# Will this change to a Trainium2 kernel pass its check?

The kernel runs 3 model parts in a row (unet, mamba780, pythia1b) on the 8 cores of one Trainium2 chip. It is written with Tile and Bass and kept as a source tree under src/, which a build step joins into one file. The check builds it, runs it in the instruction-level simulator with the race detector on, and compares the outputs with a reference. The source before the change passes.

## The change

~~~diff
--- a/src/mamba/ssd.py
+++ b/src/mamba/ssd.py
@@ -4,7 +4,7 @@
 from src.mamba import proj
 from src.mamba.config import ORDER
 LANE = {2: 3, 0: 4, 1: 2}
-INSIDE, BEFORE, DECAY, TURNED = (0, 5, 0), (3, None, 3), (None, (1, 2), (1, 2)), (4, 4, 7)
+INSIDE, BEFORE, DECAY, TURNED = (0, 5, 0), (3, None, 2), (None, (1, 2), (1, 2)), (4, 4, 7)
 def wide(col):
     return col.unsqueeze(2).to_broadcast([128, 6, 64])
 def heads(ap):
@@ -29,6 +29,17 @@
     g.tensor_tensor(heads(m["vdt"][:, b]), heads(m["vT"][:, b]), wide(m["dt"][:, b]), ALU.mult).then_inc(s.pool)
     proj.skip(kit, b, slice(0, 384), 0, 6)
     return n._replace(pool=n.pool + 2)
+def decays(kit, n, i):
+    s, b = kit.s, ORDER[i]
+    kit.nc.tensor.wait_ge(s.act, n.act)
+    kit.nc.tensor.wait_ge(s.dve, n.dve)
+    proj.decays(kit, DECAY[i], b)
+    kit.nc.scalar.wait_ge(s.dve, n.dve)
+    proj.fades(kit, n, b, (1, 2), DECAY[i])
+    return n._replace(pe=n.pe + 2, act=n.act + 6)
+def links(kit, n, i, act):
+    proj.links(kit, ORDER[i], i % 2, act - 6)
+    return n._replace(dve=n.dve + 6)
 def quadratic(kit, n, i, values_at, links_at):
     nc, m, s = kit.nc, kit.m, kit.s
     pe, b = nc.tensor, ORDER[i]
@@ -42,11 +53,12 @@
     mm.then_inc(s.pe)
     if b:
         pe.matmul(kit.ps[BEFORE[i]][:, 0:384], m["uS"][:, 4, 128 * b : 128 * b + 128], m["H"][:, b - 1], start=True, stop=True).then_inc(s.pe)
-def gated(kit, n, i, groups):
+    return n._replace(pe=n.pe + (2 if b else 1))
+def gated(kit, n, i, group):
     v, m, s = kit.nc.vector, kit.m, kit.s
     b = ORDER[i]
     inside = kit.ps[INSIDE[i]][:, 0:384]
-    v.wait_ge(s.pe, groups[-1])
+    v.wait_ge(s.pe, group)
     if b:
         v.tensor_tensor(heads(m["t1"]), heads(kit.ps[BEFORE[i]][:, 0:384]), wide(m["elr"][:, b]), ALU.mult).then_inc(s.dve)
         v.wait_ge(s.dve, n.dve + 1)
@@ -56,24 +68,13 @@
     else:
         v.tensor_tensor(m["yb"], inside, m["sz"][:, b], ALU.mult).then_inc(s.dve)
     return n._replace(dve=n.dve + (3 if b else 1))
-def chunk(kit, n, i, values_at):
+def turned(kit, n, i, gated_at):
     nc, m, s = kit.nc, kit.m, kit.s
     pe, v, g, b = nc.tensor, nc.vector, nc.gpsimd, ORDER[i]
-    if i:
-        pe.wait_ge(s.act, n.act)
-        pe.wait_ge(s.dve, n.dve)
-        proj.decays(kit, DECAY[i], b)
-        kit.nc.scalar.wait_ge(s.dve, n.dve)
-        proj.fades(kit, n, b, (1, 2), DECAY[i])
-        proj.links(kit, b, i % 2, n.act)
-        n = n._replace(pe=n.pe + 2, act=n.act + 6, dve=n.dve + 6)
-    quadratic(kit, n, i, values_at, n.dve)
-    groups = [n.pe + 1, n.pe + 2] if b else [n.pe + 1]
-    n = gated(kit, n, i, groups)._replace(pe=groups[-1])
     ys = m["ys"][:, i]
-    nc.scalar.wait_ge(s.dve, n.dve)
+    nc.scalar.wait_ge(s.dve, gated_at)
     nc.scalar.activation(m["t1"], m["yb"], ACT.Square, accum_out=ys[:, 384:386].bitcast(F32)).then_inc(s.act)
-    pe.wait_ge(s.dve, n.dve)
+    pe.wait_ge(s.dve, gated_at)
     ps = kit.psb(TURNED[i])
     for k in range(3):
         mm = pe.transpose(ps[:, 128 * k : 128 * k + 128], m["yb"][:, k::3], m["identb"])
@@ -87,4 +88,11 @@
     g.wait_ge(s.dve, n.dve + 3)
     exchange.send(kit, LANE[b], m[f"Y{b}"].bitcast(F32), ys[:, 0:386].bitcast(F32))
     return n._replace(pe=n.pe + 1, act=n.act + 1, dve=n.dve + 3, sent=n.sent + 16)
+def chunk(kit, n, i, values_at):
+    if i:
+        n = decays(kit, n, i)
+        n = links(kit, n, i, n.act)
+    n = quadratic(kit, n, i, values_at, n.dve)
+    n = gated(kit, n, i, n.pe)
+    return turned(kit, n, i, n.dve)
 
--- a/src/pythia/attn.py
+++ b/src/pythia/attn.py
@@ -58,10 +58,10 @@
         mm = pe.matmul(kit.ps[6][0:32, 256:257], m["prod"][:, e], m["onesf"][:, 0:1], start=e == 0, stop=e == 1)
     mm.then_inc(s.pe)
     return n._replace(pe=n.pe + 1)
-def turn(kit, n):
+def turn(kit, n, scored):
     nc, m, s = kit.nc, kit.m, kit.s
     v = nc.vector
-    v.wait_ge(s.pe, n.pe)
+    v.wait_ge(s.pe, scored)
     v.tensor_copy(m["s32"][:, FIRST:], kit.ps[5][:, FIRST:32]).then_inc(s.dve)
     nc.tensor.wait_ge(s.dve, n.dve + 1)
     nc.tensor.transpose(kit.ps[6][0:32, 0:128], m["s32"], m["identf"]).then_inc(s.pe)
@@ -72,7 +72,7 @@
 def softmax(kit, n):
     nc, m, s = kit.nc, kit.m, kit.s
     v, sx, p = nc.vector, m["sx"], m["pr"][:, 0:129]
-    v.wait_ge(s.dve, n.dve)
+    v.wait_ge(s.dve, n.dve - 1)
     v.tensor_reduce(sx[:, 0:1], m["sall"][:, 0:129], AX.X, ALU.max, negate=True).then_inc(s.dve)
     v.wait_ge(s.dve, n.dve + 1)
     v.tensor_scalar_mul(sx[:, 1:2], sx[:, 0:1], 0.0625).then_inc(s.dve)
--- a/src/pythia/block.py
+++ b/src/pythia/block.py
@@ -1,17 +1,26 @@
 from src.mamba import out, ssd
 from src.pythia import attn, ffn, final, norm
 def project(kit, n):
-    ready = n.dve + 24
-    n = norm.run(kit, n)
+    ready, decayed = n.dve + 24, []
+    def decays(kit, n):
+        decayed.append(ssd.decays(kit, n, 2))
+        return decayed[0]
+    n = norm.run(kit, n, decays)
+    n = ssd.links(kit, n, 2, decayed[0].act)
     n = attn.project(kit, n, ready)
     return ffn.up(kit, n, ready + 16), n
 def attend(kit, n, qkv, values):
     up = n
+    n = ssd.quadratic(kit, n, 2, values, qkv.dve)
+    inside = n.pe
     n = attn.combine(kit, n, qkv.act, qkv.dve)
     combined = n.dve
-    n = ssd.chunk(kit, n, 2, values)
+    n = ssd.gated(kit, n, 2, inside)
+    gated = n.dve
     n = attn.scores(kit, n, combined)
-    n = attn.turn(kit, n)
+    scored = n.pe
+    n = ssd.turned(kit, n, 2, gated)
+    n = attn.turn(kit, n, scored)
     n = ffn.hidden(kit, n, up.act, up.dve)
     hid = n.act - 1
     n = attn.softmax(kit, n)
@@ -19,8 +28,8 @@
     ffn.down(kit, hid)
     n = attn.weighted(kit, n)
     n = attn.values(kit, n, n.dve)
-    mixed = n.dve
+    n = ffn.attended(kit, n, n.dve)
+    n = final.send(kit, n)
     n = out.run(kit, n, 1, 0)
-    n = ffn.attended(kit, n, mixed)
-    return final.run(kit, n)
+    return final.finish(kit, n)
 
--- a/src/pythia/final.py
+++ b/src/pythia/final.py
@@ -1,12 +1,15 @@
 from src.common import exchange
 from src.common.kit import ALU
 from src.pythia.config import FIRST
-def run(kit, n):
-    nc, m, s = kit.nc, kit.m, kit.s
-    v, pe, g = nc.vector, nc.tensor, nc.gpsimd
+def send(kit, n):
+    g, m, s = kit.nc.gpsimd, kit.m, kit.s
     g.wait_ge(s.credit[0], 48)
     g.wait_ge(s.dve, n.dve)
     exchange.send(kit, 0, m["GP"], m["part"].rearrange("p c t -> p (c t)"))
+    return n._replace(sent=n.sent + 16)
+def finish(kit, n):
+    nc, m, s = kit.nc, kit.m, kit.s
+    v, pe = nc.vector, nc.tensor
     ps = kit.ps[5][:, 0:384].rearrange("p (c t) -> p c t", c=16)
     for lo, hi in ((0, 12), (12, 16)):
         pe.matmul(ps[:, lo:hi], m["identb"], m["xs"][:, lo % 12 : lo % 12 + hi - lo, FIRST:], start=lo == 0, stop=False)
@@ -25,5 +28,5 @@
     v.tensor_copy(m["orow"][:, 0:1024], kit.psb(6)[0:24]).then_inc(s.dve)
     nc.scalar.wait_ge(s.pe, n.pe + 3)
     nc.scalar.copy(m["orow"][:, 1024:2048], kit.psb(0)[0:24]).then_inc(s.act)
-    return n._replace(pe=n.pe + 3, act=n.act + 1, dve=n.dve + 2, sent=n.sent + 16)
+    return n._replace(pe=n.pe + 3, act=n.act + 1, dve=n.dve + 2)
 
--- a/src/pythia/norm.py
+++ b/src/pythia/norm.py
@@ -1,4 +1,5 @@
 from src.common import params
+from src.common import pe as pe_warm
 from src.common.kit import ALU
 from src.pythia.config import BA, BD, BM, BO, EPS, GA, GM
 from src.pythia.weights import PARAM_LOADS
@@ -14,7 +15,7 @@
     nc.vector.wait_ge(s.dve, n.dve + 1)
     nc.vector.tensor_tensor(m["bsum"], m["pp"][:, BO : BO + 16], m["pp"][:, BD : BD + 16], ALU.add).then_inc(s.dve)
     return n._replace(pe=n.pe + 1, dve=n.dve + 2)
-def run(kit, n):
+def run(kit, n, between):
     nc, m, s = kit.nc, kit.m, kit.s
     v, pe = nc.vector, nc.tensor
     x, st = m["Z2"].rearrange("p r c -> p (r c)")[R], m["lst"][R]
@@ -28,6 +29,7 @@
     mm.then_inc(s.pe)
     nc.scalar.wait_ge(s.pe, n.pe + 1)
     nc.scalar.copy(m["xs"], raw.rearrange("p (t k) -> p t k", k=32)).then_inc(s.act)
+    then = between(kit, n._replace(pe=n.pe + 1, act=n.act + 1))
     for i in range(3):
         v.bn_stats(st[:, 6 * i : 6 * i + 6], x[:, 512 * i : 512 * i + 512]).then_inc(s.dve)
     v.wait_ge(s.dve, n.dve + 1)
@@ -45,10 +47,11 @@
             pe.wait_ge(s.pool, n.pool + 1)
         else:
             pe.wait_ge(s.dve, n.dve + 5)
+        pe_warm.warm(kit, 5, 6)
         mm = pe.matmul(rows[:, i], st[:, col : col + 1].to_broadcast([32, 128]), m["identf"][R, R], start=True, stop=True)
     mm.then_inc(s.pe)
     v.wait_ge(s.act, n.act + 1)
-    v.wait_ge(s.pe, n.pe + 2)
+    v.wait_ge(s.pe, then.pe + 1)
     v.tensor_tensor(m["xh"], m["xs"], rows[:, 0:1].to_broadcast([128, 12, 32]), ALU.subtract).then_inc(s.dve)
     v.wait_ge(s.dve, n.dve + 7)
     v.tensor_tensor(m["xh"], m["xh"], rows[:, 1:2].to_broadcast([128, 12, 32]), ALU.mult).then_inc(s.dve)
@@ -57,5 +60,6 @@
         for t in range(16):
             g, b = (m["pp"][:, i + t : i + t + 1] for i in (gain, shift))
             v.tensor_scalar(m[name][:, t], m["xh"][:, t % 12], g, b, ALU.mult, ALU.add).then_inc(s.dve)
-    return n._replace(pe=n.pe + 2, act=n.act + 1, dve=n.dve + 40, pool=n.pool + 1)
+    pe_warm.warm(kit, 5, 8)
+    return then._replace(pe=then.pe + 1, dve=n.dve + 40, pool=n.pool + 1)
 
--- a/src/unet/weights.py
+++ b/src/unet/weights.py
@@ -1,16 +1,20 @@
 from concourse import bass
 from src.common import stream
 from src.unet.config import C1, C2, HEAD_PARAMS, PARAMS, ROWS, WK, WQ, WV, X
+def row(kit, name):
+    vec = kit.ins["unet_" + name]
+    return vec if len(vec.shape) == 2 else vec.unsqueeze(0)
 def begin(kit):
-    nc, m, ins, q = kit.nc, kit.m, kit.ins, kit.nc.scalar
-    stream.issue(kit, X, [(m["xo"], ins["unet_x"].rearrange("(b p) c -> p b c", p=128))])
-    row = lambda name: ins["unet_" + name] if len(ins["unet_" + name].shape) == 2 else ins["unet_" + name].unsqueeze(0)
+    m = kit.m
+    stream.issue(kit, X, [(m["xo"], kit.ins["unet_x"].rearrange("(b p) c -> p b c", p=128))])
     for i, name in enumerate(PARAMS):
-        q.dma_start(out=m["urow"][i : i + 1], in_=row(name)).then_inc(kit.s.par[0], 16)
+        kit.nc.scalar.dma_start(out=m["urow"][i : i + 1], in_=row(kit, name)).then_inc(kit.s.par[0], 16)
+def biases(kit):
+    q, m = kit.nc.sync, kit.m
     for name, dst, i in ROWS:
-        q.dma_start(out=m[dst][i : i + 1], in_=row(name)).then_inc(kit.s.par[1], 16)
+        q.dma_start(out=m[dst][i : i + 1], in_=row(kit, name)).then_inc(kit.s.par[1], 16)
     for i, name in enumerate(HEAD_PARAMS):
-        vec = ins["unet_" + name].rearrange("(t k) -> t k", k=128)
+        vec = kit.ins["unet_" + name].rearrange("(t k) -> t k", k=128)
         q.dma_start(out=m["hrow"][10 * i : 10 * i + 10], in_=vec).then_inc(kit.s.par[1], 16)
 def conv(kit, name, at):
     dst, loads = kit.m[name], []
@@ -22,6 +26,7 @@
 def convs(kit):
     begin(kit)
     conv(kit, "c1", C1)
+    biases(kit)
     for lane in range(3):
         stream.hold(kit, kit.s.recv[lane], 32)
     conv(kit, "c2", C2)
~~~

## Review

The change reorders matmuls, semaphore counts and PSUM bank use in src/mamba/ssd.py, the pythia block, and the DMA queue in src/unet/weights.py. What do the pieces of src/mamba/ssd.py wait on and write before the change?

~~~text
$ cat -n src/mamba/ssd.py | sed -n '1,80p'
1	from src.common import exchange
2	from src.common.arena import F32
3	from src.common.kit import ACT, ALU
4	from src.mamba import proj
5	from src.mamba.config import ORDER
6	LANE = {2: 3, 0: 4, 1: 2}
7	INSIDE, BEFORE, DECAY, TURNED = (0, 5, 0), (3, None, 3), (None, (1, 2), (1, 2)), (4, 4, 7)
8	def wide(col):
9	    return col.unsqueeze(2).to_broadcast([128, 6, 64])
10	def heads(ap):
11	    return ap.rearrange("p (h e) -> p h e", h=6)
12	def states(kit, n):
13	    nc, m, s = kit.nc, kit.m, kit.s
14	    v = nc.vector
15	    nc.tensor.wait_ge(s.act, n.act)
16	    nc.tensor.wait_ge(s.dve, n.dve)
17	    for b in range(2):
18	        mm = nc.tensor.matmul(kit.ps[6 + b][:, 0:384], m["pn"][:, b], m["vde"][:, b], start=True, stop=True)
19	    mm.then_inc(s.pe)
20	    v.wait_ge(s.pe, n.pe + 1)
21	    v.tensor_tensor(heads(m["t1"]), heads(kit.ps[6][:, 0:384]), wide(m["ec"][:, 1]), ALU.mult).then_inc(s.dve)
22	    v.wait_ge(s.dve, n.dve + 1)
23	    v.tensor_tensor(m["H"][:, 1], m["t1"], kit.ps[7][:, 0:384], ALU.add).then_inc(s.dve)
24	    nc.scalar.wait_ge(s.dve, n.dve + 1)
25	    nc.scalar.copy(m["H"][:, 0], kit.ps[6][:, 0:384]).then_inc(s.act)
26	    return n._replace(pe=n.pe + 1, act=n.act + 1, dve=n.dve + 2)
27	def values(kit, n, b):
28	    g, m, s = kit.nc.gpsimd, kit.m, kit.s
29	    g.tensor_tensor(heads(m["vdt"][:, b]), heads(m["vT"][:, b]), wide(m["dt"][:, b]), ALU.mult).then_inc(s.pool)
30	    proj.skip(kit, b, slice(0, 384), 0, 6)
31	    return n._replace(pool=n.pool + 2)
32	def quadratic(kit, n, i, values_at, links_at):
33	    nc, m, s = kit.nc, kit.m, kit.s
34	    pe, b = nc.tensor, ORDER[i]
35	    inside = kit.ps[INSIDE[i]][:, 0:384]
36	    pe.wait_ge(s.pool, values_at)
37	    pe.wait_ge(s.dve, links_at)
38	    pe.matmul(inside, m["identb"], m["vs"][:, b], start=True, stop=False)
39	    for h in range(6):
40	        part = slice(64 * h, 64 * h + 64)
41	        mm = pe.matmul(inside[:, part], m["lk"][:, i % 2, h], m["vdt"][:, b, part], start=False, stop=h == 5)
42	    mm.then_inc(s.pe)
43	    if b:
44	        pe.matmul(kit.ps[BEFORE[i]][:, 0:384], m["uS"][:, 4, 128 * b : 128 * b + 128], m["H"][:, b - 1], start=True, stop=True).then_inc(s.pe)
45	def gated(kit, n, i, groups):
46	    v, m, s = kit.nc.vector, kit.m, kit.s
47	    b = ORDER[i]
48	    inside = kit.ps[INSIDE[i]][:, 0:384]
49	    v.wait_ge(s.pe, groups[-1])
50	    if b:
51	        v.tensor_tensor(heads(m["t1"]), heads(kit.ps[BEFORE[i]][:, 0:384]), wide(m["elr"][:, b]), ALU.mult).then_inc(s.dve)
52	        v.wait_ge(s.dve, n.dve + 1)
53	        v.tensor_tensor(m["t1"], m["t1"], inside, ALU.add).then_inc(s.dve)
54	        v.wait_ge(s.dve, n.dve + 2)
55	        v.tensor_tensor(m["yb"], m["t1"], m["sz"][:, b], ALU.mult).then_inc(s.dve)
56	    else:
57	        v.tensor_tensor(m["yb"], inside, m["sz"][:, b], ALU.mult).then_inc(s.dve)
58	    return n._replace(dve=n.dve + (3 if b else 1))
59	def chunk(kit, n, i, values_at):
60	    nc, m, s = kit.nc, kit.m, kit.s
61	    pe, v, g, b = nc.tensor, nc.vector, nc.gpsimd, ORDER[i]
62	    if i:
63	        pe.wait_ge(s.act, n.act)
64	        pe.wait_ge(s.dve, n.dve)
65	        proj.decays(kit, DECAY[i], b)
66	        kit.nc.scalar.wait_ge(s.dve, n.dve)
67	        proj.fades(kit, n, b, (1, 2), DECAY[i])
68	        proj.links(kit, b, i % 2, n.act)
69	        n = n._replace(pe=n.pe + 2, act=n.act + 6, dve=n.dve + 6)
70	    quadratic(kit, n, i, values_at, n.dve)
71	    groups = [n.pe + 1, n.pe + 2] if b else [n.pe + 1]
72	    n = gated(kit, n, i, groups)._replace(pe=groups[-1])
73	    ys = m["ys"][:, i]
74	    nc.scalar.wait_ge(s.dve, n.dve)
75	    nc.scalar.activation(m["t1"], m["yb"], ACT.Square, accum_out=ys[:, 384:386].bitcast(F32)).then_inc(s.act)
76	    pe.wait_ge(s.dve, n.dve)
77	    ps = kit.psb(TURNED[i])
78	    for k in range(3):
79	        mm = pe.transpose(ps[:, 128 * k : 128 * k + 128], m["yb"][:, k::3], m["identb"])
80	    mm.then_inc(s.pe)
~~~

The lines of src/mamba/ssd.py left the called helpers open. Which semaphores, tiles and PSUM banks do the fades and links helpers in src/mamba/proj.py touch?

~~~text
$ cat -n src/mamba/proj.py | sed -n '130,209p'
130	    silu_conv(20, 5, 2)
131	    by_position(21, 1, 1)
132	    by_position(22, 5, 2)
133	def fades(kit, n, b, groups, banks):
134	    a, m, s = kit.nc.scalar, kit.m, kit.s
135	    for i in range(2):
136	        a.wait_ge(s.pe, n.pe + groups[i])
137	        for h in range(3):
138	            bias = m["nlr"][:, b, 3 * i + h : 3 * i + h + 1]
139	            a.activation(m["fd"][:, 3 * i + h], kit.ps[banks[i]][:, 128 * h : 128 * h + 128], ACT.Exp, bias=bias).then_inc(s.act)
140	def links(kit, b, slot, act):
141	    v, m, s = kit.nc.vector, kit.m, kit.s
142	    for h in range(6):
143	        v.wait_ge(s.act, act + 1 + h)
144	        v.tensor_tensor(m["lk"][:, slot, h], m["fd"][:, h], m["gT"][:, b], ALU.mult).then_inc(s.dve)
145	def run_dve(kit, n):
146	    nc, m, s = kit.nc, kit.m, kit.s
147	    v = nc.vector
148	    pe, act = (lambda k: v.wait_ge(s.pe, n.pe + k)), (lambda k: v.wait_ge(s.act, n.act + k))
149	    def scaled(group, bank, k):
150	        pe(group)
151	        v.tensor_tensor(m["up"][:, k, 3:387], kit.ps[bank][:, 0:384], m["rbc"], ALU.mult).then_inc(s.dve)
152	    def step(b):
153	        pe(Z_PE[b])
154	        v.scalar_tensor_tensor(m["dx"][:, b], kit.ps[Z_BANK[b]][:, 384:390], m["rst"][:, b : b + 1], m["dtb"], ALU.mult, ALU.add).then_inc(s.dve)
155	    def factors(k, bank, group):
156	        pe(group)
157	        for b, dst, f in ((0, m["vde"][:, 0], "dte"), (1, m["vde"][:, 1], "dte"), (2, m["vdt"][:, 2], "dt")):
158	            out = dst[:, 128 * k : 128 * k + 128].rearrange("p (h e) -> p h e", h=2)
159	            val = kit.psb(bank)[:, 128 * b : 128 * b + 128].rearrange("p (h e) -> p h e", h=2)
160	            v.tensor_tensor(out, val, m[f][:, b, 2 * k : 2 * k + 2].unsqueeze(2).to_broadcast([128, 2, 64]), ALU.mult).then_inc(s.dve)
161	    act(1)
162	    scaled(1, 0, 3)
163	    step(2)
164	    scaled(3, 1, 4)
165	    step(0)
166	    step(1)
167	    act(9)
168	    v.scalar_tensor_tensor(m["dt"], m["dx"], 0.0, m["dl"], ALU.max, ALU.add).then_inc(s.dve)
169	    v.wait_ge(s.dve, n.dve + 6)
170	    v.tensor_tensor(m["dA"], m["dt"], m["aneg"].unsqueeze(1).to_broadcast([128, 3, 6]), ALU.mult).then_inc(s.dve)
171	    scaled(9, 0, 0)
172	    flat = lambda name: m[name].rearrange("p b h -> p (b h)")
173	    v.wait_ge(s.dve, n.dve + 7)
174	    v.tensor_copy(m["dAb"][:, 0], flat("dA")).then_inc(s.dve)
175	    v.wait_ge(s.dve, n.dve + 9)
176	    v.tensor_tensor(flat("dx"), flat("dA"), m["dAb"][:, 0], ALU.subtract).then_inc(s.dve)
177	    v.wait_ge(s.dve, n.dve + 10)
178	    v.tensor_copy(m["dAb"][:, 1], flat("dx")).then_inc(s.dve)
179	    scaled(12, 1, 1)
180	    pe(13)
181	    v.tensor_copy(flat("lr"), kit.ps[6][:, 0:18]).then_inc(s.dve)
182	    v.tensor_scalar_mul(flat("nlr"), kit.ps[6][:, 0:18], -1.0).then_inc(s.dve)
183	    v.wait_ge(s.dve, n.dve + 13)
184	    v.tensor_tensor(flat("dte"), kit.ps[6][:, 32:50], flat("lr"), ALU.subtract).then_inc(s.dve)
185	    act(14)
186	    v.tensor_tensor(m["dte"], m["dte"], m["dt"], ALU.mult).then_inc(s.dve)
187	    links(kit, 2, 0, n.act + 14)
188	    scaled(17, 0, 2)
189	    v.wait_ge(s.dve, n.dve + 16)
190	    factors(0, 2, 19)
191	    factors(1, 1, 21)
192	    factors(2, 5, 22)
193	def run_pool(kit, n):
194	    kit.nc.gpsimd.wait_ge(kit.s.pe, n.pe + 20)
195	    exchange.grant(kit, 1, [kit.m["Y2"], kit.m["Y0"], kit.m["Y1"]])
196	    exchange.grant(kit, 2, [kit.m["Z2"]])
197	    for k in range(3):
198	        kit.nc.gpsimd.wait_ge(kit.s.act, n.act + (23, 25, 26)[k])
199	        skip(kit, 2, slice(128 * k, 128 * k + 128), 2 * k, 2)
200	def skip(kit, b, cols, head, count):
201	    m, f = kit.m, kit.m["skp"][:, head : head + count].unsqueeze(2).to_broadcast([128, count, 64])
202	    heads = lambda ap: ap.rearrange("p (h e) -> p h e", h=count)
203	    kit.nc.gpsimd.tensor_tensor(heads(m["vs"][:, b, cols]), heads(m["vT"][:, b, cols]), f, ALU.mult).then_inc(kit.s.pool)
204	def run(kit, n, xg_at):
205	    run_pe(kit, n, xg_at)
206	    run_act(kit, n)
207	    run_dve(kit, n)
208	    run_pool(kit, n)
209	    return n._replace(pe=n.pe + PE_END, act=n.act + ACT_END, dve=n.dve + DVE_END, pool=n.pool + POOL_END)
~~~

In src/mamba/proj.py, fades reads the two given banks and writes fd on scalar lines 137-139; links writes lk from fd and gT on vector lines 142-144. Hazards: (A) bank 2 as BEFORE; (B) shared counts in attn; (C) sync queue order. Which lines of src/pythia read or write banks?

~~~text
$ grep -rnE 'kit\.psb?[\[(]|warm\(|BANK|DECAY|scaled\(|factors\(' src/pythia
src/pythia/norm.py:11:    params.turn(kit, m["prows"][0:104], kit.psb(bank)[:, 0:104]).then_inc(s.pe)
src/pythia/norm.py:13:    nc.vector.tensor_copy(m["pp"][:, 0:104], kit.psb(bank)[:, 0:104]).then_inc(s.dve)
src/pythia/norm.py:23:    raw = kit.psb(3)[:, 0:384]
src/pythia/norm.py:42:    rows = kit.ps[4][:, 0:64].rearrange("p (i k) -> p i k", i=2)
src/pythia/final.py:10:    ps = kit.ps[5][:, 0:384].rearrange("p (c t) -> p c t", c=16)
src/pythia/final.py:15:        mm = pe.matmul(kit.ps[5][:, 0:384], m["identb"], m["GP"][:, r], start=False, stop=r == 7)
src/pythia/final.py:22:            mm = pe.transpose(kit.psb((6, 0)[half])[0:24, 128 * k : 128 * k + 128], m["fin"][:, 8 * half + k], m["identb"])
src/pythia/final.py:25:    v.tensor_copy(m["orow"][:, 0:1024], kit.psb(6)[0:24]).then_inc(s.dve)
src/pythia/final.py:27:    nc.scalar.copy(m["orow"][:, 1024:2048], kit.psb(0)[0:24]).then_inc(s.act)
src/pythia/attn.py:7:    halves = ((kit.ps[5], 0, 512), (kit.ps[6][:, 0:256], 512, 768))
src/pythia/attn.py:19:    qk = kit.ps[5].rearrange("p (i e) -> p i e", i=2)
src/pythia/attn.py:30:    nc.scalar.copy(m["qkvp"][:, 2], kit.ps[6][:, 0:256]).then_inc(s.act)
src/pythia/attn.py:35:    flat, ps = m["qkvp"].rearrange("p k e -> p (k e)"), kit.ps[4][:, 0:192]
src/pythia/attn.py:50:    pe, out = nc.tensor, kit.ps[5][:, 0:32]
src/pythia/attn.py:58:        mm = pe.matmul(kit.ps[6][0:32, 256:257], m["prod"][:, e], m["onesf"][:, 0:1], start=e == 0, stop=e == 1)
src/pythia/attn.py:65:    v.tensor_copy(m["s32"][:, FIRST:], kit.ps[5][:, FIRST:32]).then_inc(s.dve)
src/pythia/attn.py:67:    nc.tensor.transpose(kit.ps[6][0:32, 0:128], m["s32"], m["identf"]).then_inc(s.pe)
src/pythia/attn.py:69:    v.tensor_copy(m["sall"][:, 0:128], kit.ps[6][0:32, 0:128]).then_inc(s.dve)
src/pythia/attn.py:70:    v.tensor_copy(m["sall"][:, 128:129], kit.ps[6][0:32, 256:257]).then_inc(s.dve)
src/pythia/attn.py:89:    pt, new = kit.ps[6][:, 288:320], kit.ps[6][:, 320:352]
src/pythia/attn.py:100:    mix = kit.ps[5][:, 64:128]
src/pythia/ffn.py:3:BANKS = (1, 2, 3, 7)
src/pythia/ffn.py:13:            mm = pe.matmul(kit.ps[(3, 7)[i]][g], m["hM"][:, t], m["pup"][:, t, 512 * i : 512 * i + 512], start=t < 4, stop=t >= 12)
src/pythia/ffn.py:16:    nc.vector.tensor_copy(m["upS"][:, 0:512], kit.ps[3]).then_inc(s.dve)
src/pythia/ffn.py:18:    nc.scalar.copy(m["upS"][:, 512:1024], kit.ps[7]).then_inc(s.act)
src/pythia/ffn.py:22:    ps = kit.ps[1][:, 0:256]
src/pythia/ffn.py:37:    for k, bank in enumerate(BANKS):
src/pythia/ffn.py:38:        mm = kit.nc.tensor.matmul(kit.ps[bank][g], lhs, rhs[:, 512 * k : 512 * k + 512], start=i < 4, stop=last)
src/pythia/ffn.py:56:    for k, bank in enumerate(BANKS):
src/pythia/ffn.py:60:        (nc.scalar.copy(out, kit.ps[bank]).then_inc(s.act) if k % 2 else nc.vector.tensor_copy(out, kit.ps[bank]).then_inc(s.dve))
src/pythia/ffn.py:64:        mm = pe.matmul(kit.ps[4][:, 32 * c : 32 * c + 32], m["dsb"][:, 128 * c : 128 * c + 128], m["sel4b"], start=True, stop=True)
src/pythia/ffn.py:67:    nc.vector.tensor_copy(m["part"], kit.ps[4].rearrange("p (c t) -> p c t", c=16)[:, :, FIRST:]).then_inc(s.dve)
src/pythia/cache.py:9:        ps = kit.psb(banks[i % 2])
~~~

The listing shows banks 4, 5 and 6 in src/pythia/attn.py, banks 1, 2, 3, 7, and 4 in src/pythia/ffn.py, banks 5, 6, 0 in src/pythia/final.py. What counts do the attn functions wait on?

~~~text
$ cat -n src/pythia/attn.py | sed -n '1,80p'
1	from src.common.kit import ACT, ALU, AX
2	from src.pythia.config import FIRST, QKV, V
3	from src.pythia.weights import PARAM_LOADS
4	def project(kit, n, ready):
5	    nc, m, s = kit.nc, kit.m, kit.s
6	    v, pe = nc.vector, nc.tensor
7	    halves = ((kit.ps[5], 0, 512), (kit.ps[6][:, 0:256], 512, 768))
8	    for load in range(QKV, QKV + 3):
9	        pe.wait_ge(s.ring[load % 8], 16 * (load // 8 + 1))
10	    pe.wait_ge(s.par[4], 16 * PARAM_LOADS)
11	    for t in range(16):
12	        pe.wait_ge(s.dve, ready - 15 + t)
13	        g = slice(32 * (t % 4), 32 * (t % 4) + 32)
14	        for ps, a, b in halves:
15	            pe.matmul(ps[g], m["hA"][:, t], m["pqkv"][:, t, a:b], start=t < 4, stop=t >= 12 and t % 4 != 0)
16	    for ps, a, b in halves:
17	        mm = pe.matmul(ps[0:32], m["ones"][0:1, 0:32], m["brow"][:, a:b], start=False, stop=True)
18	    mm.then_inc(s.pe)
19	    qk = kit.ps[5].rearrange("p (i e) -> p i e", i=2)
20	    lo, hi = qk[:, :, 0:32], qk[:, :, 32:64]
21	    cos, sin = (m["cs"][:, i : i + 1].to_broadcast([128, 2, 32]) for i in range(2))
22	    v.wait_ge(s.pe, n.pe + 1)
23	    for i, (a, b) in enumerate(((lo, cos), (hi, sin), (hi, cos), (lo, sin))):
24	        v.tensor_tensor(m["rt"][:, i], a, b, ALU.mult).then_inc(s.dve)
25	    v.tensor_copy(m["qkvp"][:, 0:2, 64:256], qk[:, :, 64:256]).then_inc(s.dve)
26	    v.wait_ge(s.dve, n.dve + 4)
27	    v.tensor_tensor(m["qkvp"][:, 0:2, 0:32], m["rt"][:, 0], m["rt"][:, 1], ALU.subtract).then_inc(s.dve)
28	    v.tensor_tensor(m["qkvp"][:, 0:2, 32:64], m["rt"][:, 2], m["rt"][:, 3], ALU.add).then_inc(s.dve)
29	    nc.scalar.wait_ge(s.pe, n.pe + 1)
30	    nc.scalar.copy(m["qkvp"][:, 2], kit.ps[6][:, 0:256]).then_inc(s.act)
31	    return n._replace(pe=n.pe + 1, act=n.act + 1, dve=n.dve + 7)
32	def combine(kit, n, act, dve):
33	    nc, m, s = kit.nc, kit.m, kit.s
34	    v = nc.vector
35	    flat, ps = m["qkvp"].rearrange("p k e -> p (k e)"), kit.ps[4][:, 0:192]
36	    nc.tensor.wait_ge(s.act, act)
37	    nc.tensor.wait_ge(s.dve, dve)
38	    for i in range(6):
39	        mm = nc.tensor.matmul(ps[:, 32 * i : 32 * i + 32], flat[:, 128 * i : 128 * i + 128], m["sel4b"], start=True, stop=True)
40	    mm.then_inc(s.pe)
41	    v.wait_ge(s.pe, n.pe + 1)
42	    v.tensor_copy(m["qT"], ps[:, 0:64].rearrange("p (e t) -> p e t", e=2)).then_inc(s.dve)
43	    v.tensor_copy(m["qkvT"].rearrange("p k t -> p (k t)"), ps).then_inc(s.dve)
44	    v.memset(m["s32"], 0.0).then_inc(s.dve)
45	    v.wait_ge(s.dve, n.dve + 2)
46	    v.tensor_tensor(m["prod"], m["qkvT"][:, 0:2], m["qkvT"][:, 2:4], ALU.mult).then_inc(s.dve)
47	    return n._replace(pe=n.pe + 1, dve=n.dve + 4)
48	def scores(kit, n, dve):
49	    nc, m, s = kit.nc, kit.m, kit.s
50	    pe, out = nc.tensor, kit.ps[5][:, 0:32]
51	    pe.wait_ge(s.dve, dve - 3)
52	    for b in range(24):
53	        t = FIRST + b
54	        for e in range(2):
55	            pe.matmul(out[:, t : t + 1], m["KT"][:, b, e], m["qT"][:, e, t : t + 1], start=e == 0, stop=e == 1)
56	    pe.wait_ge(s.dve, dve)
57	    for e in range(2):
58	        mm = pe.matmul(kit.ps[6][0:32, 256:257], m["prod"][:, e], m["onesf"][:, 0:1], start=e == 0, stop=e == 1)
59	    mm.then_inc(s.pe)
60	    return n._replace(pe=n.pe + 1)
61	def turn(kit, n):
62	    nc, m, s = kit.nc, kit.m, kit.s
63	    v = nc.vector
64	    v.wait_ge(s.pe, n.pe)
65	    v.tensor_copy(m["s32"][:, FIRST:], kit.ps[5][:, FIRST:32]).then_inc(s.dve)
66	    nc.tensor.wait_ge(s.dve, n.dve + 1)
67	    nc.tensor.transpose(kit.ps[6][0:32, 0:128], m["s32"], m["identf"]).then_inc(s.pe)
68	    v.wait_ge(s.pe, n.pe + 1)
69	    v.tensor_copy(m["sall"][:, 0:128], kit.ps[6][0:32, 0:128]).then_inc(s.dve)
70	    v.tensor_copy(m["sall"][:, 128:129], kit.ps[6][0:32, 256:257]).then_inc(s.dve)
71	    return n._replace(pe=n.pe + 1, dve=n.dve + 3)
72	def softmax(kit, n):
73	    nc, m, s = kit.nc, kit.m, kit.s
74	    v, sx, p = nc.vector, m["sx"], m["pr"][:, 0:129]
75	    v.wait_ge(s.dve, n.dve)
76	    v.tensor_reduce(sx[:, 0:1], m["sall"][:, 0:129], AX.X, ALU.max, negate=True).then_inc(s.dve)
77	    v.wait_ge(s.dve, n.dve + 1)
78	    v.tensor_scalar_mul(sx[:, 1:2], sx[:, 0:1], 0.0625).then_inc(s.dve)
79	    nc.scalar.wait_ge(s.dve, n.dve + 2)
80	    nc.scalar.activation(p, m["sall"][:, 0:129], ACT.Exp, bias=sx[:, 1:2], scale=0.0625, accum_out=sx[:, 2:3]).then_inc(s.act)
~~~

In the changed block ssd.links stands before attn.project, so qkv.dve counts the links; in combine the tensor engine waits for qkv.act and qkv.dve (lines 36-37). Hazard (D): bank 7 is read by scalar in ffn.up (line 18) and rewritten by the turned transposes. What orders that read, and does ffn.hidden add dve increments between turn and softmax?

~~~text
$ cat -n src/pythia/ffn.py | sed -n '1,68p'
1	from src.common.kit import ACT, ALU
2	from src.pythia.config import BU, DOWN, FIRST, OUT, UP
3	BANKS = (1, 2, 3, 7)
4	def up(kit, n, ready):
5	    nc, m, s = kit.nc, kit.m, kit.s
6	    pe = nc.tensor
7	    for load in range(UP, UP + 4):
8	        pe.wait_ge(s.ring[load % 8], 16 * (load // 8 + 1))
9	    for t in range(16):
10	        pe.wait_ge(s.dve, ready - 15 + t)
11	        g = slice(32 * (t % 4), 32 * (t % 4) + 32)
12	        for i in range(2):
13	            mm = pe.matmul(kit.ps[(3, 7)[i]][g], m["hM"][:, t], m["pup"][:, t, 512 * i : 512 * i + 512], start=t < 4, stop=t >= 12)
14	    mm.then_inc(s.pe)
15	    nc.vector.wait_ge(s.pe, n.pe + 1)
16	    nc.vector.tensor_copy(m["upS"][:, 0:512], kit.ps[3]).then_inc(s.dve)
17	    nc.scalar.wait_ge(s.pe, n.pe + 1)
18	    nc.scalar.copy(m["upS"][:, 512:1024], kit.ps[7]).then_inc(s.act)
19	    return n._replace(pe=n.pe + 1, act=n.act + 1, dve=n.dve + 1)
20	def hidden(kit, n, act, dve):
21	    nc, m, s = kit.nc, kit.m, kit.s
22	    ps = kit.ps[1][:, 0:256]
23	    nc.tensor.wait_ge(s.act, act)
24	    nc.tensor.wait_ge(s.dve, dve)
25	    for k in range(8):
26	        mm = nc.tensor.matmul(ps[:, 32 * k : 32 * k + 32], m["upS"][:, 128 * k : 128 * k + 128], m["sel4b"], start=True, stop=True)
27	    mm.then_inc(s.pe)
28	    bias = m["pp"][:, BU : BU + 8].unsqueeze(2).to_broadcast([128, 8, 32])
29	    nc.vector.wait_ge(s.pe, n.pe + 1)
30	    nc.vector.tensor_tensor(m["pre"], ps.rearrange("p (k t) -> p k t", k=8), bias, ALU.add).then_inc(s.dve)
31	    nc.scalar.wait_ge(s.dve, n.dve + 1)
32	    nc.scalar.activation(m["hid"], m["pre"], ACT.Gelu_apprx_tanh).then_inc(s.act)
33	    nc.scalar.activation(m["sx"][:, 4:5], m["mhalf"][0:32], ACT.Exp).then_inc(s.act)
34	    return n._replace(pe=n.pe + 1, act=n.act + 2, dve=n.dve + 1)
35	def product(kit, i, lhs, rhs, last):
36	    g = slice(32 * (i % 4), 32 * (i % 4) + 32)
37	    for k, bank in enumerate(BANKS):
38	        mm = kit.nc.tensor.matmul(kit.ps[bank][g], lhs, rhs[:, 512 * k : 512 * k + 512], start=i < 4, stop=last)
39	    return mm
40	def down(kit, act):
41	    pe, m, s = kit.nc.tensor, kit.m, kit.s
42	    for load in range(DOWN, DOWN + 4):
43	        pe.wait_ge(s.ring[load % 8], 16 * (load // 8 + 1))
44	    pe.wait_ge(s.act, act)
45	    rows = [m[name][:, k] for name, count in (("pdA", 2), ("pdB", 1), ("pdC", 2), ("pdD", 3)) for k in range(count)]
46	    for k in range(8):
47	        product(kit, k, m["hid"][:, k], rows[k], k in (6, 7))
48	def attended(kit, n, dve):
49	    nc, m, s = kit.nc, kit.m, kit.s
50	    pe = nc.tensor
51	    pe.wait_ge(s.ring[OUT % 8], 16 * (OUT // 8 + 1))
52	    pe.wait_ge(s.dve, dve)
53	    for e in range(2):
54	        mm = product(kit, 8 + e, m["mixT"][:, e], m["pwo"][:, e], True)
55	    mm.then_inc(s.pe)
56	    for k, bank in enumerate(BANKS):
57	        out = m["dsb"][:, 512 * k : 512 * k + 512]
58	        engine = (nc.vector, nc.scalar)[k % 2]
59	        engine.wait_ge(s.pe, n.pe + 1)
60	        (nc.scalar.copy(out, kit.ps[bank]).then_inc(s.act) if k % 2 else nc.vector.tensor_copy(out, kit.ps[bank]).then_inc(s.dve))
61	    for c in range(16):
62	        if c % 4 == 0:
63	            pe.wait_ge(*((s.act, n.act + c // 8 + 1) if c // 4 % 2 else (s.dve, n.dve + c // 8 + 1)))
64	        mm = pe.matmul(kit.ps[4][:, 32 * c : 32 * c + 32], m["dsb"][:, 128 * c : 128 * c + 128], m["sel4b"], start=True, stop=True)
65	    mm.then_inc(s.pe)
66	    nc.vector.wait_ge(s.pe, n.pe + 2)
67	    nc.vector.tensor_copy(m["part"], kit.ps[4].rearrange("p (c t) -> p c t", c=16)[:, :, FIRST:]).then_inc(s.dve)
68	    return n._replace(pe=n.pe + 2, act=n.act + 2, dve=n.dve + 3)
~~~

hidden adds one dve increment (line 30), so n.dve - 1 in softmax reaches the last sall copy. up's scalar copy of bank 7 raises act to up.act (line 18), and hidden's wait (line 23) comes after turned. Do the last lines of chunk hold another act wait?

~~~text
$ cat -n src/mamba/ssd.py | sed -n '72,89p'
72	    n = gated(kit, n, i, groups)._replace(pe=groups[-1])
73	    ys = m["ys"][:, i]
74	    nc.scalar.wait_ge(s.dve, n.dve)
75	    nc.scalar.activation(m["t1"], m["yb"], ACT.Square, accum_out=ys[:, 384:386].bitcast(F32)).then_inc(s.act)
76	    pe.wait_ge(s.dve, n.dve)
77	    ps = kit.psb(TURNED[i])
78	    for k in range(3):
79	        mm = pe.transpose(ps[:, 128 * k : 128 * k + 128], m["yb"][:, k::3], m["identb"])
80	    mm.then_inc(s.pe)
81	    v.wait_ge(s.pe, n.pe + 1)
82	    for k in range(3):
83	        part = slice(128 * k, 128 * k + 128)
84	        v.tensor_scalar_mul(ys[:, part], ps[:, part], m["gob"][:, k : k + 1]).then_inc(s.dve)
85	    g.wait_ge(s.credit[1], 32)
86	    g.wait_ge(s.act, n.act + 1)
87	    g.wait_ge(s.dve, n.dve + 3)
88	    exchange.send(kit, LANE[b], m[f"Y{b}"].bitcast(F32), ys[:, 0:386].bitcast(F32))
89	    return n._replace(pe=n.pe + 1, act=n.act + 1, dve=n.dve + 3, sent=n.sent + 16)
~~~

The earlier lines left the link between psb(7) and ps[7] open. Does src/common/kit.py make psb a view of the same PSUM bank?

~~~text
$ cat -n src/common/kit.py | sed -n '1,35p'
1	from typing import NamedTuple
2	from concourse import mybir
3	from src.common import arena
4	ACT = mybir.ActivationFunctionType
5	ALU = mybir.AluOpType
6	AX = mybir.AxisListType
7	RING = 8
8	LANES = 8
9	class N(NamedTuple):
10	    pe: int = 0
11	    act: int = 0
12	    dve: int = 0
13	    pool: int = 0
14	    sent: int = 0
15	class Sems:
16	    def __init__(self, tc):
17	        self.pe, self.act, self.dve, self.pool = (tc.alloc_semaphore(f"{n}_at") for n in ("pe", "act", "dve", "pool"))
18	        self.par = [tc.alloc_semaphore(f"par{i}") for i in range(5)]
19	        self.ring = [tc.alloc_semaphore(f"ring{i}") for i in range(RING)]
20	        self.sent, self.gone, self.settled = (tc.alloc_semaphore(n) for n in ("sent", "gone", "settled"))
21	        self.recv = [tc.alloc_semaphore(f"recv{i}", fresh=True) for i in range(LANES)]
22	        self.credit = [tc.alloc_semaphore(f"credit{i}", fresh=True) for i in range(4)]
23	def whole(tensor):
24	    return tensor[tuple(slice(None) for _ in tensor.shape)]
25	class Kit:
26	    def __init__(self, tc, ins, outs, rows):
27	        self.tc, self.nc = tc, tc.nc
28	        self.ins = {k: whole(v) for k, v in ins.items()}
29	        self.outs = [whole(o) for o in outs]
30	        self.m = arena.place(tc.nc, rows)
31	        self.ps = arena.banks(tc.nc)
32	        self.s = Sems(tc)
33	        self.core = {}
34	    def psb(self, bank):
35	        return self.ps[bank].bitcast(arena.BF16)
~~~

chunk has no later act wait on the tensor engine: lines 76-83 wait on dve and pe, and line 35 of src/common/kit.py makes psb a bitcast of the same bank, so hazard D is unguarded as far as read. Hazard C: what stands ahead of the biases on sync in convs?

~~~text
$ cat -n src/unet/weights.py | sed -n '1,43p'
1	from concourse import bass
2	from src.common import stream
3	from src.unet.config import C1, C2, HEAD_PARAMS, PARAMS, ROWS, WK, WQ, WV, X
4	def begin(kit):
5	    nc, m, ins, q = kit.nc, kit.m, kit.ins, kit.nc.scalar
6	    stream.issue(kit, X, [(m["xo"], ins["unet_x"].rearrange("(b p) c -> p b c", p=128))])
7	    row = lambda name: ins["unet_" + name] if len(ins["unet_" + name].shape) == 2 else ins["unet_" + name].unsqueeze(0)
8	    for i, name in enumerate(PARAMS):
9	        q.dma_start(out=m["urow"][i : i + 1], in_=row(name)).then_inc(kit.s.par[0], 16)
10	    for name, dst, i in ROWS:
11	        q.dma_start(out=m[dst][i : i + 1], in_=row(name)).then_inc(kit.s.par[1], 16)
12	    for i, name in enumerate(HEAD_PARAMS):
13	        vec = ins["unet_" + name].rearrange("(t k) -> t k", k=128)
14	        q.dma_start(out=m["hrow"][10 * i : 10 * i + 10], in_=vec).then_inc(kit.s.par[1], 16)
15	def conv(kit, name, at):
16	    dst, loads = kit.m[name], []
17	    for j in range(3):
18	        rows = kit.ins["unet_w_" + name][j].rearrange("(r x) c -> r x c", x=160)
19	        loads.append((dst[:, 8 * j : 8 * j + 8], rows[:, 0:128].rearrange("r (k t) c -> r k (t c)", t=8)))
20	        loads.append((dst[:, 24 + 2 * j : 26 + 2 * j], rows[:, 128:160].rearrange("r (k t) c -> r k (t c)", t=2)))
21	    return stream.issue(kit, at, [(d.rearrange("p t c -> p (t c)"), s) for d, s in loads])
22	def convs(kit):
23	    begin(kit)
24	    conv(kit, "c1", C1)
25	    for lane in range(3):
26	        stream.hold(kit, kit.s.recv[lane], 32)
27	    conv(kit, "c2", C2)
28	def heads(kit, name, at):
29	    core, loads = kit.core["sync"], []
30	    for lo, col in ((0, core * 128), (128, core // 4 * 128 + 1024)):
31	        dst = kit.m["w" + name][:, :, lo : lo + 128]
32	        rows = kit.ins["unet_w_" + name][:, bass.ds(col, 128)].rearrange("(r x) c -> r x c", x=160)
33	        loads.append((dst[:, 0:8], rows[:, 0:128].rearrange("r x c -> x r c")))
34	        loads += [(dst[:, 8 + a], rows[:, 128 + 16 * a : 144 + 16 * a]) for a in range(2)]
35	    return stream.issue(kit, at, loads)
36	def projections(kit, names):
37	    if "sync" not in kit.core:
38	        kit.core["sync"] = kit.nc.sync.partition_id()
39	    for name in names:
40	        at = heads(kit, name, {"k": WK, "q": WQ, "v": WV}[name])
41	    if "v" in names:
42	        src = kit.ins["unet_w_o"].rearrange("(t p) c -> p t c", p=128)
43	        stream.issue(kit, at, [(kit.m["wo"], src)])
~~~

The biases would follow conv c1 and stand before the three holds of src/unet/weights.py lines 25-26, so the holds do not block them. Does stream.issue itself wait on the ring on the sync engine before a load?

~~~text
$ grep -rnE . src/common/stream.py
1:from src.common.kit import RING
2:def hold(kit, sem, value):
3:    kit.nc.sync.wait_ge(sem, value)
4:def issue(kit, first, loads, engine=None):
5:    q, ring = engine or kit.nc.sync, kit.s.ring
6:    loads = list(loads)
7:    for i, (dst, src) in enumerate(loads, first):
8:        if i >= RING:
9:            q.wait_ge(ring[i % RING], 16 * (i // RING))
10:        q.dma_start(out=dst, in_=src).then_inc(ring[i % RING], 16)
11:    return first + len(loads)
12:def rows(tensor):
13:    return tensor.rearrange("(t p) c -> p t c", p=128)
~~~

Which lines of src/unet name the bias tiles, X and C1?

~~~text
$ grep -rnE 'crow|urow_o|hrow|HEAD_PARAMS|def bias|C1 ?=|C1, |X, |intake\.run|^(def|    def) ' src/unet
src/unet/intake.py:5:from src.unet.config import B1, EPS, G1, HEAD_PARAMS, PARAMS, X
src/unet/intake.py:6:def own(kit, n):
src/unet/intake.py:32:def parameters(kit, n):
src/unet/intake.py:44:def head_parameters(kit, n):
src/unet/intake.py:46:    g, core, k = nc.gpsimd, kit.core["gpsimd"], 10 * len(HEAD_PARAMS)
src/unet/intake.py:49:    params.turn(kit, m["hrow"], kit.psb(7)[:, 0:k]).then_inc(s.pe)
src/unet/intake.py:57:def run(kit, n):
src/unet/config.py:5:ROWS = (("b_c1c", "crow1", 0), ("time", "crow1", 1), ("b_c2c", "crow2", 0), ("b_o", "urow_o", 0))
src/unet/config.py:14:HEAD_PARAMS = ("b_q", "b_k", "b_v")
src/unet/config.py:17:X, C1, C2, WK, WQ, WV, WO, END = 0, 1, 7, 13, 19, 25, 31, 32
src/unet/output.py:5:def project(kit, n):
src/unet/output.py:18:    conv.bias(kit, mine, m["urow_o"], slice(0, 128), 512, start=True, stop=False)
src/unet/output.py:23:    conv.bias(kit, other, m["urow_o"], slice(128, 160), 512, start=False, stop=False)
src/unet/output.py:29:def run(kit, n):
src/unet/attn.py:3:from src.common.kit import ACT, ALU, AX, N
src/unet/attn.py:13:def scores(kit, n, b):
src/unet/attn.py:19:def project_pe(kit, n):
src/unet/attn.py:22:    def weights(first):
src/unet/attn.py:25:    def tiles(bank, w, lo, rhs, width):
src/unet/attn.py:31:    def values(b):
src/unet/attn.py:58:def attend_pe(kit, n):
src/unet/attn.py:61:    def turn_mix(b):
src/unet/attn.py:90:def run_act(kit, n):
src/unet/attn.py:93:    def key(i, group):
src/unet/attn.py:96:    def value(i, group):
src/unet/attn.py:99:    def exps(b):
src/unet/attn.py:105:    def mixed(b):
src/unet/attn.py:123:def run_dve(kit, n):
src/unet/attn.py:126:    def query(i, group):
src/unet/attn.py:130:    def maxima(b):
src/unet/attn.py:134:            v.tensor_reduce(sm[:, u : u + 1], kit.ps[(2 + h, 6 + h)[b % 2]], AX.X, ALU.max, negate=True).then_inc(s.dve)
src/unet/attn.py:151:def run_pool(kit, n):
src/unet/attn.py:164:def run(kit, n):
src/unet/plan.py:1:from src.common.arena import BF16, F32, U_AT, U_C1, U_C2, U_IN, U_O, U_QKV
src/unet/plan.py:20:    ("rp", E + 4960, (128, 512), F32, U_C1, U_O),
src/unet/plan.py:22:    ("crow1", E + 7328, (2, 160), BF16, U_IN, U_C1),
src/unet/plan.py:23:    ("crow2", E + 7648, (1, 160), BF16, U_IN, U_C2),
src/unet/plan.py:24:    ("urow_o", E + 7968, (1, 160), BF16, U_IN, U_O),
src/unet/plan.py:25:    ("hrow", E + 8288, (30, 128), BF16, U_IN, U_IN),
src/unet/conv.py:4:from src.unet.config import B2, B3, C1, C2, EPS, G2, G3
(68 lines in all)
~~~

The sync queue is free ahead of the biases: X is 0 and C1 is 1, so its loads number 0 to 6, below RING 8 and without ring waits; hazard C is closed. The earlier lines left the position of qkv and up inside the pythia block to the diff. Does src/pythia/block.py give attend an n after ffn.up while qkv is the count before it, so that old chunk waited for up.act?

~~~text
$ cat -n src/pythia/block.py | sed -n '1,25p'
1	from src.mamba import out, ssd
2	from src.pythia import attn, ffn, final, norm
3	def project(kit, n):
4	    ready = n.dve + 24
5	    n = norm.run(kit, n)
6	    n = attn.project(kit, n, ready)
7	    return ffn.up(kit, n, ready + 16), n
8	def attend(kit, n, qkv, values):
9	    up = n
10	    n = attn.combine(kit, n, qkv.act, qkv.dve)
11	    combined = n.dve
12	    n = ssd.chunk(kit, n, 2, values)
13	    n = attn.scores(kit, n, combined)
14	    n = attn.turn(kit, n)
15	    n = ffn.hidden(kit, n, up.act, up.dve)
16	    hid = n.act - 1
17	    n = attn.softmax(kit, n)
18	    n = out.run(kit, n, 0, 0)
19	    ffn.down(kit, hid)
20	    n = attn.weighted(kit, n)
21	    n = attn.values(kit, n, n.dve)
22	    mixed = n.dve
23	    n = out.run(kit, n, 1, 0)
24	    n = ffn.attended(kit, n, mixed)
25	    return final.run(kit, n)
~~~

src/pythia/block.py line 7 returns the n after ffn.up and, second, the n before it as qkv, so old chunk waited for up.act while qkv.act is one less. What does the check report for bank 7?

## Verdict

1. The change moves decays, fades and links for chunk 2 into project, splits chunk, and lets combine and scores run between quadratic and turned. BEFORE[2] becomes bank 2; TURNED[2] stays bank 7.
2. Bank 7: ffn.up line 18 reads ps[7] on scalar and raises act to up.act. Line 79 of ssd.py transposes into psb(7), the same bank (kit.py line 35). Before, ssd.py line 63 made the tensor engine wait for n.act, which included up.act.
3. Now that wait stands in decays, before ffn.up. After it, quadratic waits for pool and dve, combine for qkv.act (one below up.act), scores and turned for dve. The vector work between waits for pe and dve, so no chain leads from the scalar copy to the transposes; hidden's up.act wait comes later.
4. Closed: bank 2, since links wait for every fade and quadratic waits for qkv.dve; softmax, since hidden adds one dve; biases, which precede the holds, with ring loads 0 to 6.
5. Bank 7 weighs most: two engines access it unordered.

Forecast: data race.

## The check

~~~text
tile_stack_unet_mamba780_pythia1b.py: 36 modules, 1851 lines
E   concourse.bass_interp.WorkerRaceCondition: Worker process crashed during simulation: 1 (exit code 1), 2 (exit code 1), 3 (exit code 1), 4 (exit code 1), 5 (exit code 1), 6 (exit code 1), 7 (exit code 1), 8 (exit code 1)
E   Worker 1 raised bass_rust.PsumBankConflict: PSUM bank conflict (core 0): PE WRITE(bank7) and the earlier Activation READ(bank7) both use PSUM bank 7, partitions 0-31, and nothing orders them: the earlier instruction is Activation instruction #146 and engine PE is only synchronized with Activation instructions through #145. Two engines may not access one 2048-byte PSUM bank within the same 32-partition quadrant at the same time, reads included and whether or not their bytes overlap (here partitions 0-127 on Activation and 0-127 on PE): the bank is one single-ported RAM per partition and the hardware does not arbitrate. On trn2 the NEFF runs to completion and NRT reports TRAINIUM_NC_ERROR_TYPE_PSUM_COLLISION (NRT_EXEC_COMPLETED_WITH_ERR, code 1004), a colliding read can return corrupted data and a colliding Activation or DVE write is mostly dropped; measured for every pairing of a PE write, an Activation read or write and a DVE read or write in one block, clean across quadrants and across banks. Order the two with a semaphore wait, or put them on different banks. (neuron-cc's sched
E   Prior Instruction I-2487 : ACT TensorCopy wait:S[pe_at]>=106 out=[dt.bfloat16@timed_kernel/upS_227_set+512:[[1024, 128], [1, 512]]] in=[dt.float32@bank7_set:[[512, 128], [1, 512]]]  update:S[act_at]++1 layer=timed_kernel
E   Current Instruction I-2576 :  PE Matmult wait:S[dve_at]>=317 out=[dt.bfloat16@bank7_set:[[1024, 128], [1, 128]]] in=[dt.bfloat16@timed_kernel/identb_95_set:[[128, 128], [1, 128]], dt.bfloat16@timed_kernel/yb_154_set:[[384, 128], [3, 128]]] start_tensor_calc=True stop_tensor_calc=True is_transpose=True tile_size=(128, 128) tile_position=(0, 0)  layer=timed_kernel
E   Prior READ AP: PhysicalAccessPattern(ap=[[512, 128], [1, 512]], offset=0, dtype=dt.float32, dynamic_ap_info=None, memref='bank7', memsetref='bank7_set', shape_register=None, bass_ap=None)
E   Current WRITE AP: PhysicalAccessPattern(ap=[[1024, 128], [1, 128]], offset=0, dtype=dt.bfloat16, dynamic_ap_info=None, memref='bank7', memsetref='bank7_set', shape_register=None, bass_ap=None)
E   Prior Instruction Traceback:
E     File "test_sim_stack_unet_mamba780_pythia1b.py", line 1161, in test_tile_stack_unet_mamba780_pythia1b
E       _rtest()
E     File "test_sim_stack_unet_mamba780_pythia1b.py", line 867, in test_tile_stack_unet_mamba780_pythia1b
E       _ret = tile_stack_unet_mamba780_pythia1b_kernel(tc, ins, outs)
E     File "src/main.py:10, in tile_stack_unet_mamba780_pythia1b_kernel
E       schedule__run(kit)
E     File "src/schedule.py:64, in schedule__run
E       n, qkv = pythia_block__project(kit, n)
E     File "src/pythia/block.py:11, in pythia_block__project
E       return pythia_ffn__up(kit, n, ready + 16), n
E     File "src/pythia/ffn.py:18, in pythia_ffn__up
E       nc.scalar.copy(m["upS"][:, 512:1024], kit.ps[7]).then_inc(s.act)
E   Current Instruction Traceback:
E     File "test_sim_stack_unet_mamba780_pythia1b.py", line 1161, in test_tile_stack_unet_mamba780_pythia1b
E       _rtest()
E     File "test_sim_stack_unet_mamba780_pythia1b.py", line 867, in test_tile_stack_unet_mamba780_pythia1b
E       _ret = tile_stack_unet_mamba780_pythia1b_kernel(tc, ins, outs)
E     File "src/main.py:10, in tile_stack_unet_mamba780_pythia1b_kernel
E       schedule__run(kit)
E     File "src/schedule.py:67, in schedule__run
E       n = pythia_block__attend(kit, n, qkv, values)
E     File "src/pythia/block.py:22, in pythia_block__attend
E       n = mamba_ssd__turned(kit, n, 2, gated)
E     File "src/mamba/ssd.py:80, in mamba_ssd__turned
E       mm = pe.transpose(ps[:, 128 * k : 128 * k + 128], m["yb"][:, k::3], m["identb"])
E   (The other workers' errors are in this exception's `raised`, and on stderr.)
1 failed
~~~

## Finding the cause

The check reports for bank 7 a PsumBankConflict: PE write in turned against the earlier Activation read in ffn.up, with PE synchronized through Activation #145 and not #146. Does one act wait before the transposes let the changed kernel pass?

The message names bank 7: instruction I-2487, the scalar copy of ps[7] in ffn.up (src/pythia/ffn.py line 18), is Activation #146, and I-2576, the transpose in turned (src/mamba/ssd.py line 80), waits for dve 317. PE is ordered with Activation through #145 only, which is the qkv copy that combine awaits through qkv.act. The old chunk waited for n.act, with up.act in it, before any of its matmuls. The change moved that wait into decays, which norm.run calls before ffn.up, so nothing orders the copy before the transposes. In turned for i = 2, n.act equals up.act, because quadratic, combine, gated and scores add no act, so a wait for n.act there restores the order.

~~~diff
--- a/src/mamba/ssd.py
+++ b/src/mamba/ssd.py
@@ -74,6 +74,7 @@
     ys = m["ys"][:, i]
     nc.scalar.wait_ge(s.dve, gated_at)
     nc.scalar.activation(m["t1"], m["yb"], ACT.Square, accum_out=ys[:, 384:386].bitcast(F32)).then_inc(s.act)
+    pe.wait_ge(s.act, n.act)
     pe.wait_ge(s.dve, gated_at)
     ps = kit.psb(TURNED[i])
     for k in range(3):
~~~

The kernel will likely pass: the tensor engine then waits for the scalar copy of bank 7 before the transposes, and n.act is reached by scalar instructions that stand ahead of the Square in turned and do not wait for these transposes, so no deadlock is expected.

~~~text
tile_stack_unet_mamba780_pythia1b.py: 36 modules, 1852 lines
Relative error of output 0 in the simulator: 3.719e-03
Relative error of output 1 in the simulator: 5.310e-03
Relative error of output 2 in the simulator: 6.141e-03
1 passed
~~~

## Why

In src/pythia/ffn.py, up copies bank 7 into upS on the scalar engine and raises act_at. In src/mamba/ssd.py, turned has the tensor engine transpose yb into the same bank for chunk 2. Before the change, chunk made the tensor engine wait there for an act count that included that copy. The change moved this wait into decays, which norm.run calls before ffn.up; the later wait in combine, for qkv.act, is one count short of the copy. The check raised PsumBankConflict: the copy was Activation #146, while PE was synchronized through #145. Adding only a wait for n.act before the transposes in turned made the kernel pass.

In these runs, chunk 2's transposes into bank 7 passed where the tensor engine first waited for an act count including up's copy, and failed where its act waits stopped one short.

Read before the verdict: src/mamba/ssd.py:1-80, src/mamba/proj.py:130-209, src/pythia/attn.py:1-80, src/pythia/ffn.py:1-68, src/mamba/ssd.py:72-89, src/common/kit.py:1-35, src/unet/weights.py:1-43, src/pythia/block.py:1-25.
